# Will this change to a Trainium2 kernel pass its check?

The kernel runs 3 model parts in a row (siglip, confl, internlm) on the 8 cores of one Trainium2 chip. It is written with Tile and Bass and kept as a source tree under src/, which a build step joins into one file. The check builds it, runs it in the instruction-level simulator with the race detector on, and compares the outputs with a reference. The source before the change passes.

## The change

~~~diff
--- a/src/common/exchange.py
+++ b/src/common/exchange.py
@@ -10,4 +10,7 @@
     nc.gpsimd.remote_sem_update_broadcast(s.hello, s.sent, release=[])
 def sent(nc, s):
     nc.gpsimd.wait_ge(s.sent, 16 * s.sends)
+def window(nc, s):
+    sent(nc, s)
+    nc.gpsimd.nop().then_inc(s.window, 1)
 
--- a/src/common/sems.py
+++ b/src/common/sems.py
@@ -3,7 +3,7 @@
 vec_in1 vec_in2 vec_in3 qk_pe qk_dve qk_act v_pe
 v_act v_dve res_pe h1_act h1_dve vec_in cst_dve vec_pe vec_dve rot_pe rot_dve
 rot_act tab_pe tab_dve norm_in glu_pe glu_act glu_dve cv_pe cv_dve cv_tr
-cv_act nb_pe nb_dve ns_dve sent sent0 il_rms il_new il_pt norm_in2 y2_pe y2_act kt_pe kt_act il_pe il_dve il_act il_sq fold_dve il_fold
+cv_act window nb_pe nb_dve ns_dve sent sent0 il_rms il_new il_pt norm_in2 y2_pe y2_act kt_pe kt_act il_pe il_dve il_act il_sq fold_dve il_fold
 fold_pe fold_w fold_k hand_pe y_dve""".split()
 HALVES = ["own_pe", "own_dve", "own_act", "res_in"]
 REMOTE = ["gat0", "gat1", "sct00", "sct01", "sct10", "sct11", "conv", "yout0", "yout1", "yout2", "last", "free", "hello", "rms"]
--- a/src/common/warm.py
+++ b/src/common/warm.py
@@ -2,6 +2,9 @@
     zeros = a["sel"][:, 0, 16:17].broadcast_to([128, 512])
     for _ in range(n):
         nc.tensor.matmul(a.f32(bank), a["ident"][:, :], zeros, start=True, stop=True, skip_group_check=True)
+def shift(nc, a, n, bank):
+    for _ in range(n):
+        nc.tensor.matmul(a.f32(bank, 1), a["ident"][:, :], a["sel"][:, 0, 16:17], start=True, stop=True, skip_group_check=True)
 def table(nc, a, func, i):
     nc.scalar.activation(a["junk"][0:1, i : i + 1], a["ident32"][0:1, 0:1], func)
 
--- a/src/internlm/mix.py
+++ b/src/internlm/mix.py
@@ -35,10 +35,12 @@
                 last = b % n == n - 2 and i == 1
                 x = t.matmul(out[:, b % n : b % n + 2, :], a[f"v{part}"][:, c // 2, i, :], weights[:, b // 2, i, :, :], start=False, stop=last, skip_group_check=True)
         x.then_inc(s.il_pe, 1)
-        nc.vector.wait_ge(s.il_pe, 9 + half)
-        nc.vector.tensor_copy(a["mixI"][:, :, mine], ps.rearrange("p (g b) -> p g b", g=2)).then_inc(s.il_dve, 1)
+        eng, copy, sem = ((nc.vector, nc.vector.tensor_copy, s.il_dve), (nc.scalar, nc.scalar.copy, s.il_act))[half]
+        eng.wait_ge(s.il_pe, 9 + half)
+        copy(a["mixI"][:, :, mine], ps.rearrange("p (g b) -> p g b", g=2)).then_inc(sem, 1)
 def gather(nc, a, s):
-    nc.gpsimd.wait_ge(s.il_dve, 9)
+    nc.gpsimd.wait_ge(s.il_dve, 8)
+    nc.gpsimd.wait_ge(s.il_act, 6)
     exchange.gather(nc, s, a["hall0"][:, :, 0:256], a["mixI"][:, :, :].rearrange("p g b -> p (g b)"), s.gat[0])
 def project(nc, a, s, stream, arrived):
     t, ps = nc.tensor, a.f32(OUT, 256)
@@ -53,6 +55,6 @@
     x.then_inc(s.il_pe, 1)
     nc.vector.wait_ge(s.il_pe, 11)
     nc.vector.tensor_copy(a["y2o"][:, :], ps).then_inc(s.il_dve, 1)
-    nc.gpsimd.wait_ge(s.il_dve, 10)
+    nc.gpsimd.wait_ge(s.il_dve, 9)
     outputs.send_columns(nc, s, a["y2all"], a["y2o"][:, :], s.last)
 
--- a/src/prologue.py
+++ b/src/prologue.py
@@ -44,13 +44,13 @@
     cplan.load(nc, a, stream, ins, cplan.WO)
     cplan.load(nc, a, stream, ins, cplan.PW2)
     nc.sync.wait_ge(s.vec_pe, 4)
-    wait(s.gat[1], 2)
-    keys(0, 2)
+    nc.sync.wait_ge(s.window, 1)
+    keys(0, 3)
     wait(s.sct[0][1], 2)
-    keys(2, 3)
     cplan.load(nc, a, stream, ins, cplan.WQ)
+    keys(3, 4)
     wait(s.sct[1][1], 2)
-    keys(3, 5)
+    keys(4, 5)
     wait(s.sct[0][1], 3)
     keys(5, 7)
     wait(s.gat[1], 4)
--- a/src/schedule.py
+++ b/src/schedule.py
@@ -37,6 +37,7 @@
     warm(nc, a, 3, 2)
     schain.settle(nc, a, s, 1)
     own.launch(nc, a, s, 1, 0, 288)
+    exchange.window(nc, s)
     own.save(nc, a, s, 1, 0, 288)
     fold1()
     warm(nc, a, 7, 2)
@@ -171,9 +172,9 @@
         prologue.bulk(nc, a, s, stream, ins, pid)
         blocks(nc, a, s, stream, vs, vc, full)
         tail(nc, a, s, full)
+        own.rows(nc, a, s, 0, own.place(a, 0, 5, 256))
         mix.values(nc, a, s, stream)
         mix.gather(nc, a, s)
-        own.rows(nc, a, s, 0, own.place(a, 0, 5, 256))
         own.average(nc, a, s, 0, 5)
         chain.final(nc, a, s, 0, 5)
         nc.gpsimd.wait_ge(s.y_dve, 4)
--- a/src/siglip/attn.py
+++ b/src/siglip/attn.py
@@ -1,4 +1,5 @@
 from src.common import attention, gains, mlp
+from src.common.warm import shift
 from src.siglip import chain, ff, plan, qkv
 from src.siglip.config import D, DH
 def run(nc, a, s, stream):
@@ -6,6 +7,7 @@
     k = lambda hd: a["kT"][:, hd, :]
     v = lambda c, hd: a["V"][:, c, hd * DH : hd * DH + DH]
     mix = lambda hd, h: a["mixT"][0:DH, hd, h * 256 : h * 256 + 256]
+    shift(nc, a, 45, 1)
     for sem in (s.qk_dve, s.qk_act):
         nc.tensor.wait_ge(sem, 2)
     def fill():
~~~

## Review

The change moves a key load behind a new semaphore named window, moves half of a copy to the scalar engine and adds 45 matmuls. What order do the calls in src/schedule.py have around exchange.window?

~~~text
$ cat -n src/schedule.py | sed -n '1,80p'
1	from concourse import mybir
2	from src import prologue
3	from src.common import exchange, gains, mlp, outputs, own, plan, vectors
4	from src.common.arena import Arena
5	from src.common.exchange import ARRIVE
6	from src.common.sems import Sems
7	from src.common.stream import Stream
8	from src.common.warm import table, warm
9	from src.confl import attn, chain, conv, ff, tables
10	from src.confl import plan as cplan
11	from src.confl import qkv as cqkv
12	from src.internlm import keys, mix, scores, spread
13	from src.internlm import qkv as iqkv
14	from src.siglip import attn as sattn
15	from src.siglip import chain as schain
16	from src.siglip import ff as sff
17	from src.siglip import start
18	ACT = mybir.ActivationFunctionType
19	BF = mybir.dt.bfloat16
20	def blocks(nc, a, s, stream, vs, vc, full):
21	    S, C = (lambda n: a["vecS"][:, vs.col[n] :]), (lambda n: a["vecC"][:, vc.col[n] :])
22	    C1 = lambda n: C(n)[:, 0:1]
23	    key = lambda c: keys.chunk(nc, a, s, stream, c, (4, 7))
24	    got = lambda h, k, factor, seeded=False: chain.collect(nc, a, s, h, k, factor, seeded)
25	    take = lambda h: chain.handover(nc, a, s, h, 1, 288)
26	    go = lambda h, k: chain.settle(nc, a, s, h, k)
27	    out = lambda h, k: own.launch(nc, a, s, h, k, 256)
28	    keep = lambda h, k: own.save(nc, a, s, h, k, 256)
29	    sattn.run(nc, a, s, stream)
30	    table(nc, a, ACT.Gelu_apprx_tanh, 0)
31	    schain.settle(nc, a, s, 0)
32	    gains.add(nc, s, gains.M, (S("b_up")[:, 0:4], a.f32(7, 4)), (S("b_up")[0:26, 4:5], a.f32(7, 5)[0:26, 4:5]))
33	    own.launch(nc, a, s, 0, 0, 288)
34	    own.save(nc, a, s, 0, 0, 288)
35	    schain.collect(nc, a, s, 1)
36	    fold1 = ff.fold(nc, a, s, stream, "f1", gains.F1, 4, cplan.F1UP, C("b_f1up")[:, 0:4])
37	    warm(nc, a, 3, 2)
38	    schain.settle(nc, a, s, 1)
39	    own.launch(nc, a, s, 1, 0, 288)
40	    own.save(nc, a, s, 1, 0, 288)
41	    fold1()
42	    warm(nc, a, 7, 2)
43	    up_bias = S("b_up")[:, 0:5]
44	    sff.up(nc, a, s, stream, 0, up_bias, {})
45	    tables.loaded(nc, s, stream)
46	    tables.expand(nc, a, s, stream, a["taps"])
47	    cqkv.clear(nc, a, s)
48	    sff.down(nc, a, s, stream, 0, {})
49	    sff.up(nc, a, s, stream, 1, up_bias, {3: lambda: take(0), 4: lambda: go(0, 1)})
50	    sff.down(nc, a, s, stream, 1, {1: lambda: out(0, 1)})
51	    table(nc, a, ACT.Silu, 1)
52	    tables.turn(nc, a, s)
53	    warm(nc, a, 3, 4)
54	    up1 = lambda h, hooks: ff.up(nc, a, s, stream, h, "f1", 10 + 4 * h, 3, C("b_f1up"), cplan.F1UP, hooks)
55	    down1 = lambda h, hooks: ff.down(nc, a, s, stream, h, "f1", 10 + 4 * h, (24 + 4 * h, 20 + 4 * h, 4), cplan.F1DOWN, hooks)
56	    up1(0, {2: lambda: take(1), 3: lambda: go(1, 1)})
57	    down1(0, {0: lambda: out(1, 1)})
58	    nc.tensor.wait_ge(s.tab_dve, 3)
59	    key(0)
60	    cqkv.fold(nc, a, s, stream, C("b_q")[:, 0:3])
61	    nc.tensor.wait_ge(s.up_act, 14)
62	    warm(nc, a, 7, 0)
63	    up1(1, {2: lambda: got(0, 2, 0.5), 3: lambda: go(0, 2)})
64	    down1(1, {})
65	    nc.gpsimd.wait_ge(s.sct[1][1], ARRIVE * 3)
66	    out(0, 2)
67	    own.seed(nc, a, s, 1, 2, 256)
68	    key(1)
69	    got(1, 2, 0.5, True)
70	    go(1, 2)
71	    nc.tensor.wait_ge(s.kt_act, 4)
72	    warm(nc, a, 10, 0)
73	    cqkv.project(nc, a, s, stream, 0, 4, C1)
74	    out(1, 2)
75	    cqkv.rotate(nc, a, s, 0)
76	    warm(nc, a, 4, 5)
77	    cqkv.project(nc, a, s, stream, 1, 4, C1)
78	    table(nc, a, ACT.Exp, 2)
79	    cqkv.rotate(nc, a, s, 1)
80	    keep(1, 2)
~~~

Those lines show that own.launch and own.save stand at lines 39 and 40 with the new window call to come between them. What does the rest of src/schedule.py from line 160 show about own.rows and the last waits?

~~~text
$ cat -n src/schedule.py | sed -n '160,200p'
160	    for table in plan.tables():
161	        a.place(table)
162	    s, stream = Sems(tc), Stream(tc)
163	    vs, vc, vt = vectors.Vectors(), vectors.Vectors(), vectors.Vectors()
164	    rows = (outs[0], outs[1][0:256, :], outs[1][256:512, :])
165	    full = [nc.dram_tensor(f"full{i}", list(o.shape), BF) for i, o in enumerate(rows)]
166	    done = {(s.fin, 1): [full[0][:, :]], (s.fin1, 1): [full[2][:, :]], (s.fin3, 1): [full[1][:, :]], (s.fin2, 1): a.listed(None, range(8))}
167	    with tc.tile_critical(name="layers", done=done):
168	        pid = prologue.first(nc, a, s, stream, ins, vs, vc, vt)
169	        start.run(nc, a, s, stream, a["vecS"][:, vs.col["b_q"] :], lambda: prologue.first_columns(nc, a, s, vs), lambda: prologue.columns(nc, a, s, vs, vt, vc),
170	                  lambda: prologue.small(nc, a, s, stream, ins))
171	        prologue.bulk(nc, a, s, stream, ins, pid)
172	        blocks(nc, a, s, stream, vs, vc, full)
173	        tail(nc, a, s, full)
174	        mix.values(nc, a, s, stream)
175	        mix.gather(nc, a, s)
176	        own.rows(nc, a, s, 0, own.place(a, 0, 5, 256))
177	        own.average(nc, a, s, 0, 5)
178	        chain.final(nc, a, s, 0, 5)
179	        nc.gpsimd.wait_ge(s.y_dve, 4)
180	        outputs.send(nc, s, s.yout2, (full[1], a["y1_0"][:, :], 0))
181	        outputs.arrived(nc.scalar, s.yout2, 1)
182	        nc.scalar.nop().then_inc(s.fin3, 1)
183	        mix.project(nc, a, s, stream, 7)
184	        outputs.arrived(nc.sync, s.yout0, 2)
185	        nc.sync.nop().then_inc(s.fin, 1)
186	        exchange.sent(nc, s)
187	        nc.gpsimd.wait_ge(s.sent0, outputs.ENGINES.bit_count() * 5)
188	        nc.gpsimd.wait_ge(s.hello, 16)
189	        outputs.arrived(nc.gpsimd, s.last, 1)
190	        nc.gpsimd.nop().then_inc(s.fin2, 1)
191	    for i in (0, 2, 1):
192	        outputs.store(nc.sync, rows[i], full[i], pid < 1)
193	    nc.sync.dma_start(out=outs[2][:, :], in_=a["y2all"][:, :, :].rearrange("p q w -> p (q w)"), cond=pid < 1)
~~~

Line 176 places own.rows at own.place with h 0, k 5 and width 256, and what that does was not shown there. Which engines, banks and semaphores does src/common/own.py name in rows, place, average and launch?

~~~text
$ cat -n src/common/own.py | sed -n '1,80p'
1	from concourse import mybir
2	from src.common import exchange
3	from src.common.exchange import ARRIVE
4	from src.common.rsqrt import rsqrt1
5	ALU = mybir.AluOpType
6	BANK = 5
7	BIAS = (0, 1, 4, 5, 6, 7)
8	DIRECT = ((0, 3, 4), (0, 2, 3, 4, 5))
9	HALVED = (2, 5)
10	def place(a, h, k, W):
11	    if k < 0:
12	        return a.f32(h, W)
13	    return a.f32(BANK + h, W) if k in DIRECT[h] else a["xown"][:, h, 0:W]
14	def ones(a, h, k):
15	    return (a["selh"], a["selgh"]) if k in DIRECT[h] and k in HALVED else (a["sel"], a["selg"])
16	def stat(a, h):
17	    return a.bank[BANK + h][:, 500:502]
18	def epsilon(nc, a, h, k, first):
19	    return nc.tensor.matmul(stat(a, h), a["ones1"][:, :], a["eps"][:, int(k > 0), :], start=first, stop=False, skip_group_check=True)
20	def seed(nc, a, s, h, k, W):
21	    t, ps, direct = nc.tensor, a.f32(BANK + h, W), k in DIRECT[h]
22	    t.wait_ge(s.own_dve[h], 2 * k + 2)
23	    t.wait_ge(s.own_act[h], sum(j < k for j in DIRECT[h]))
24	    if direct:
25	        t.matmul(ps, a["ident32"][:, :], a["xown"][:, h, 0:W], start=True, stop=False, skip_group_check=True)
26	    epsilon(nc, a, h, k, not direct)
27	    t.matmul(ps, ones(a, h, k)[1][:, :], a["brow"][:, BIAS[k], 0:W], start=False, stop=False, skip_group_check=True)
28	def total(nc, a, s, h, k, W):
29	    t, ps, recv, sel = nc.tensor, a.f32(BANK + h, W), a[f"recv{h}"], ones(a, h, k)[0]
30	    for u in range(2):
31	        t.wait_ge(s.sct[h][u], ARRIVE * (k + 1))
32	        for g in range(4):
33	            i = t.matmul(ps[32 * g : 32 * g + 32, :], sel[:, u, :], recv[:, u, g * W : g * W + W], start=False, stop=u == 1, skip_group_check=True)
34	    i.then_inc(s.own_pe[h], 1)
35	def add(nc, a, s, h, k, W, factor):
36	    v, x = nc.vector, a["xown"][:, h, 0:W]
37	    v.drain()
38	    v.wait_ge(s.own_pe[h], 2 * k + 2)
39	    if k not in DIRECT[h]:
40	        v.scalar_tensor_tensor(x, a.f32(BANK + h, W), factor, x, ALU.mult, ALU.add)
41	        v.drain()
42	def update(nc, a, s, h, k, W, factor=1.0):
43	    add(nc, a, s, h, k, W, factor)
44	    rows(nc, a, s, h, place(a, h, k, W))
45	def rows(nc, a, s, h, x):
46	    v, st, mv = nc.vector, a["st"][:, h, :], a["mv"][:, h, :]
47	    v.bn_stats(st, x)
48	    v.drain()
49	    v.bn_aggr(mv, st)
50	    v.drain()
51	    v.scalar_tensor_tensor(mv[:, 1:2], mv[:, 0:1], mv[:, 0:1], mv[:, 1:2], ALU.mult, ALU.add).then_inc(s.own_dve[h], 1)
52	def average(nc, a, s, h, k):
53	    nc.tensor.wait_ge(s.own_dve[h], 2 * k + 3)
54	    nc.tensor.matmul(stat(a, h), a["gsum"][:, :], a["mv"][:, h, :], start=False, stop=True, skip_group_check=True).then_inc(s.own_pe[h], 1)
55	def moments(nc, a, s, h, k):
56	    v, ps, tot = nc.vector, stat(a, h), a["tot"][:, h, :]
57	    v.wait_ge(s.own_pe[h], 2 * k + 3)
58	    v.tensor_scalar(tot[:, 2:3], ps[:, 0:1], ps[:, 0:1], ps[:, 1:2], ALU.mult, ALU.subtract)
59	    return ps[:, 0:1], rsqrt1(v, tot[:, 2:3], a["nw"][:, h, :])
60	def normalize(nc, a, s, h, k, W):
61	    mean, r = moments(nc, a, s, h, k)
62	    nc.vector.drain()
63	    nc.vector.tensor_scalar(a[f"xn{h}"][:, 0:W], place(a, h, k, W), mean, r, ALU.subtract, ALU.mult)
64	    turn(nc, a, s, h, W)
65	def turn(nc, a, s, h, W):
66	    v, xn, K = nc.vector, a[f"xn{h}"][:, 0:W], W // 32
67	    v.drain()
68	    v.transpose(a[f"hsend{h}"][:, 0:W].rearrange("p (c t) -> p c t", c=K), xn.rearrange("p (q c) -> p c q", c=K)).then_inc(s.own_dve[h], 1)
69	def save(nc, a, s, h, k, W):
70	    nc.scalar.wait_ge(s.own_dve[h], 2 * k + 4)
71	    nc.scalar.copy(a["xown"][:, h, 0:W], place(a, h, k, W)).then_inc(s.own_act[h], 1)
72	def launch(nc, a, s, h, k, W, hold=True):
73	    nc.gpsimd.wait_ge(s.own_dve[h], 2 * k + 4)
74	    exchange.gather(nc, s, a[f"hall{h}"][:, :, 0:W], a[f"hsend{h}"][:, 0:W], s.gat[h])
75	    if hold:
76	        exchange.sent(nc, s)
~~~

Lines 166 to 190 give the final waits. What do the loads and waits of the bulk prologue in src/prologue.py order on the sync queue?

~~~text
$ cat -n src/prologue.py | sed -n '1,80p'
1	from src.common import consts, exchange, gains, vectors
2	from src.common.exchange import ARRIVE
3	from src.confl import plan as cplan
4	from src.internlm import plan as iplan
5	from src.siglip import entry, qkv
6	from src.siglip import plan as splan
7	def first(nc, a, s, stream, ins, vs, vc, vt):
8	    pid = nc.scalar.partition_id()
9	    entry.load(nc, a, s, ins, pid)
10	    splan.vectors(vs, ins)
11	    vectors.load(nc.sync, vs, a["rowS"], s.vec_in, slice(splan.FIRST))
12	    splan.load(nc, a, stream, ins)
13	    consts.make(nc, a, s)
14	    exchange.prepare(nc, s)
15	    cplan.vectors(vc, vt, ins)
16	    iplan.vectors(vc, vt, ins)
17	    cplan.vectors_pid(vc, ins, pid)
18	    vectors.load(nc.sync, vs, a["rowS"], s.vec_in1, slice(splan.FIRST, None))
19	    vectors.load(nc.sync, vt, a["rowT"], s.vec_in3)
20	    vectors.load(nc.sync, vc, a["rowC"], s.vec_in2, slice(-cplan.PIDS))
21	    vectors.load(nc.scalar, vc, a["rowC"], s.vec_in2, slice(-cplan.PIDS, None))
22	    here = nc.sync.partition_id()
23	    nc.tensor.wait_ge(s.con_dve, 1)
24	    return here
25	def first_columns(nc, a, s, vs):
26	    ps = a.f32(7, vs.w)
27	    vectors.columns(nc, a, vs, a["rowS"], ps, (s.vec_in, 16 * splan.FIRST), s.vec_pe, slice(0, 18))
28	    nc.scalar.wait_ge(s.vec_pe, 1)
29	    nc.scalar.copy(a["biasA"][:, :], ps[:, 0:9])
30	    nc.scalar.copy(a["gainA"][:, :], ps[:, 9:18]).then_inc(s.col_act, 1)
31	def small(nc, a, s, stream, ins):
32	    for eng in (nc.scalar, nc.gpsimd):
33	        eng.wait_ge(s.gat[1], ARRIVE)
34	    gains.load(nc.gpsimd, a, s, ins)
35	    splan.load_rows(nc, a, stream, ins)
36	    cplan.load_rows(nc, a, stream, ins)
37	def bulk(nc, a, s, stream, ins, pid):
38	    wait = lambda sem, n: nc.sync.wait_ge(sem, ARRIVE * n)
39	    keys = lambda *r: iplan.keys(nc.sync, a, stream, ins, range(*r))
40	    values = lambda *r: iplan.values(nc.sync, a, stream, ins, range(*r))
41	    wait(s.gat[1], 1)
42	    splan.load_rest(nc, a, s, stream, ins)
43	    cplan.load_first(nc, a, stream, ins)
44	    cplan.load(nc, a, stream, ins, cplan.WO)
45	    cplan.load(nc, a, stream, ins, cplan.PW2)
46	    nc.sync.wait_ge(s.vec_pe, 4)
47	    wait(s.gat[1], 2)
48	    keys(0, 2)
49	    wait(s.sct[0][1], 2)
50	    keys(2, 3)
51	    cplan.load(nc, a, stream, ins, cplan.WQ)
52	    wait(s.sct[1][1], 2)
53	    keys(3, 5)
54	    wait(s.sct[0][1], 3)
55	    keys(5, 7)
56	    wait(s.gat[1], 4)
57	    cplan.load_gated(nc, a, s, ins, pid)
58	    iplan.weights(nc.sync, a, stream, ins)
59	    values(0, 2)
60	    cplan.load_norm(nc, a, s, ins)
61	    wait(s.gat[1], 5)
62	    cplan.load_last(nc.sync, a, stream, ins, cplan.F2UP)
63	    values(2, 3)
64	    wait(s.conv, 1)
65	    cplan.load_last(nc.sync, a, stream, ins, cplan.F2DOWN)
66	    wait(s.sct[1][1], 5)
67	    iplan.last(nc.sync, a, stream, ins)
68	    wait(s.gat[0], 6)
69	    values(3, 4)
70	    wait(s.sct[1][1], 6)
71	    keys(7, 8)
72	    wait(s.gat[1], 7)
73	    values(4, 8)
74	def columns(nc, a, s, vs, vt, vc):
75	    ps = a.f32(7, vs.w)
76	    nc.tensor.wait_ge(s.col_act, 1)
77	    vectors.columns(nc, a, vs, a["rowS"], ps, (s.vec_in1, 16 * (len(vs.loads) - splan.FIRST)), s.vec_pe, slice(18, None))
78	    vectors.keep(nc, ps, a["vecS"][:, 0 : vs.w], (s.vec_pe, 2), s.vec_dve)
79	    for i, (vec, row, sem, out) in enumerate(((vt, "rowT", s.vec_in3, "taps"), (vc, "rowC", s.vec_in2, "vecC"))):
80	        ps = a.f32((2, 4)[i], vec.w)
~~~

The prologue waited on gat[1] and sct counts before keys; the tile placement stands open. What tile names does src/internlm/plan.py give to the key loads and the values?

~~~text
$ cat -n src/internlm/plan.py | sed -n '1,80p'
1	KEY = range(40, 48)
2	VAL = range(50, 58)
3	W = range(60, 66)
4	WO = 66
5	KB, KQ, VB = 16, 8, 32
6	def vectors(vec, row, ins):
7	    for t in range(2):
8	        vec.add(f"ilm_g{t}", ins["internlm_g_a"][1024 * t : 1024 * t + 1024], 8)
9	    for n in ("cos", "sin"):
10	        row.add(n, ins[f"internlm_{n}"][0, :], starts=(0, 64))
11	def keys(eng, a, stream, ins, chunks):
12	    src = ins["internlm_k_past"].rearrange("(c b) k (q r) e -> c (b k q) (r e)", b=KB, q=KQ)
13	    for c in chunks:
14	        stream.load(eng, KEY[c], a["kTc"][:, KB * c : KB * c + KB, :].rearrange("p b e -> p (b e)"), src[c, :, :])
15	def values(eng, a, stream, ins, chunks):
16	    for c in chunks:
17	        src = ins["internlm_v_past"][KB * c : KB * c + KB].rearrange("(n z) k (p x) e -> z p (n k) (x e)", z=2, x=2)
18	        part, lo = divmod(KB * c, VB)
19	        for z in range(2):
20	            out = a[f"v{part}"][64 * z : 64 * z + 64, lo // 2 : lo // 2 + KB // 2, :, :].rearrange("p n x e -> p n (x e)")
21	            stream.load(eng, VAL[c] + 100 * (1 - z), out, src[z])
22	def weights(eng, a, stream, ins):
23	    for i, n in enumerate("qkv"):
24	        for t in range(2):
25	            src = ins[f"internlm_w_{n}"][1024 * t : 1024 * t + 1024, :].rearrange("(p c) n -> p c n", c=8)
26	            stream.load(eng, W[2 * i + t], a[f"iw_{n}"][:, 8 * t : 8 * t + 8, :], src)
27	def last(eng, a, stream, ins):
28	    stream.load(eng, WO, a["iw_o"][:, :, :], ins["internlm_w_o"].rearrange("(k p) n -> p k n", p=128))
~~~

The key tile offsets are still unread. Where does src/common/plan.py place the slab tables and which tiles share bytes with the keys?

~~~text
$ cat -n src/common/plan.py | sed -n '1,80p'
1	from concourse import mybir
2	BF, F = mybir.dt.bfloat16, mybir.dt.float32
3	SLAB = 208896
4	def chain(o, end, *items):
5	    out = {}
6	    for name, dtype, *shape in items:
7	        n = 4 if dtype == F else 2
8	        for s in shape[1:]:
9	            n *= s
10	        out[name] = (o, shape, dtype)
11	        o += -(-n // 32) * 32
12	    assert o <= end, (items[0][0], o, end)
13	    return out
14	def constants():
15	    yield chain(0, 2176, ("ident", BF, 128, 128), ("sel", BF, 128, 2, 32), ("gsum", F, 128, 128), ("selg", BF, 4, 128),
16	                ("perm", BF, 128, 128), ("fold", F, 128, 32), ("ident32", F, 128, 128), ("junk", F, 128, 8), ("ones", F, 128, 1), ("parity", F, 128, 2))
17	    yield chain(208352, 208896, ("ones1", F, 1, 128), ("eps", F, 1, 2, 2))
18	    yield chain(2176, 11072, ("biasA", BF, 128, 9), ("gainA", F, 128, 9), ("vecS", F, 128, 64),
19	                ("vecC", F, 128, 64), ("taps", F, 128, 17), ("brow", BF, 4, 8, 288), ("qkvb", F, 128, 6))
20	def owner():
21	    both = lambda name, dtype, n: ((name + "0", dtype, 128, n), (name + "1", dtype, 128, n))
22	    yield chain(11072, 22528, ("xown", F, 128, 2, 288), *both("xn", BF, 288), *both("tmp", F, 288),
23	                *both("hsend", BF, 288), ("st", F, 128, 2, 6), ("mv", F, 128, 2, 2), ("tot", F, 128, 2, 4), ("nw", F, 128, 2, 8),
24	                *both("y0_", BF, 288), *both("y1_", BF, 256), ("y2", BF, 128, 256),
25	                ("selh", BF, 128, 2, 32), ("selgh", BF, 4, 128))
26	def exchange():
27	    both = lambda name, *shape: ((name + "0", BF, *shape), (name + "1", BF, *shape))
28	    yield chain(22528, 55296, *both("hall", 128, 8, 288), *both("part", 128, 2, 1152), *both("recv", 128, 2, 1152), *both("hid", 128, 5, 256))
29	    yield chain(50176, 55296, ("y2all", BF, 128, 8, 256))
30	    yield chain(31744, 40960, ("h1", BF, 128, 9, 512))
31	    yield chain(50176, 55296, ("x64", BF, 64, 1152))
32	def scratch():
33	    yield chain(55296, 67776, ("qT", BF, 128, 2, 512), ("kT", BF, 128, 2, 512), ("V", BF, 128, 4, 144), ("P", BF, 128, 3, 512),
34	                ("PT", BF, 128, 2, 512), ("mixT", BF, 128, 2, 512), ("sm", F, 128, 4, 4))
35	    yield chain(55296, 67776, ("rowS", BF, 1, 5632))
36	    yield chain(67776, 86272, ("cs", BF, 128, 2, 4, 32), ("cexp", BF, 128, 8, 128), ("cosT", BF, 128, 512), ("sinT", BF, 128, 512),
37	                ("swap", BF, 128, 128), ("diag", BF, 128, 15, 128), ("uT", BF, 128, 526), ("qraw", BF, 128, 512), ("kraw", BF, 128, 512),
38	                ("vraw", BF, 128, 2, 256), ("rt", F, 128, 2, 256), ("sig", F, 128, 2, 256), ("cst", F, 128, 4, 6), ("cmv", F, 128, 4, 2),
39	                ("csq", F, 128, 2, 4), ("ctot", F, 128, 2, 4), ("cstall", F, 128, 8, 8), ("cn", BF, 128, 4, 128))
40	    yield chain(68288, 70336, ("inverse", BF, 128, 3, 128))
41	    yield chain(67776, 86272, ("it1", F, 128, 256), ("it2", F, 128, 128), ("rot", F, 128, 128), ("prod", F, 128, 256), ("vT", BF, 128, 128),
42	                ("vN", BF, 128, 128), ("qI", BF, 128, 128, 2), ("sT", F, 128, 256), ("im", F, 128, 6), ("isum", F, 128, 10),
43	                ("iP", F, 128, 2, 129), ("iPz", BF, 128, 2, 2, 2, 64), ("idiag", BF, 128, 2, 128), ("iPT", BF, 128, 2, 64, 2, 2), ("mixI", BF, 128, 2, 128), ("y2o", BF, 128, 256),
44	                ("rms1", F, 128, 1), ("rms", F, 128, 1), ("rscale", F, 128, 1))
45	def weights():
46	    yield chain(86272, 94464, ("normL", BF, 128, 2, 256), ("gcol", BF, 128, 41), ("bcol", BF, 128, 41), ("gain", F, 128, 41))
47	    yield chain(94880, 128480, ("sw_qkv", BF, 128, 3, 9, 144), ("sw_o", BF, 128, 2, 1152), ("sw_up", BF, 128, 9, 538), ("sw_down", BF, 128, 5, 1152))
48	    yield chain(94464, 102656, ("v0", BF, 128, 16, 2, 128))
49	    yield chain(102656, 110848, ("v1", BF, 128, 16, 2, 128))
50	    yield chain(112096, 128480, ("v2", BF, 128, 16, 2, 128), ("v3", BF, 128, 16, 2, 128))
51	    yield chain(128480, 175584, ("cw_f1up", BF, 128, 8, 512), ("cw_f1down", BF, 128, 4, 1024), ("cw_qkv", BF, 128, 3, 8, 128), ("cw_o", BF, 128, 1, 1024),
52	                ("cw_pw1", BF, 128, 2, 8, 128), ("cw_pw2", BF, 128, 1, 1024), ("cw_f2up", BF, 128, 8, 512), ("cw_f2down", BF, 128, 4, 1024))
53	    yield chain(128480, 144864, ("iw_q", BF, 128, 16, 256), ("iw_k", BF, 128, 16, 128), ("iw_v", BF, 128, 16, 128))
54	    yield chain(144864, 153056, ("iw_o", BF, 128, 16, 256))
55	    yield chain(175584, SLAB, ("kTc", BF, 128, 128, 128))
56	    yield chain(191968, 208352, ("rowT", BF, 1, 2048), ("sg_qkv", BF, 128, 3, 9, 144))
57	    yield chain(191968, 201664, ("sg_up", BF, 128, 9, 538))
58	    yield chain(175584, 191968, ("rowC", BF, 1, 4096))
59	def tables():
60	    for part in (constants, owner, exchange, scratch, weights):
61	        yield from part()
~~~

Plan lines 55 to 58 place kTc at 175584, with rowC at the same byte and rowT, sg_qkv and sg_up from 191968; chunk size by plan line 5 and line 14 is 16 times 128 times 2, so 4096 bytes. Which banks do the lines of src/siglip/qkv.py write and read?

~~~text
$ cat -n src/siglip/qkv.py | sed -n '1,80p'
1	from concourse import mybir
2	from src.common import tokens
3	from src.common.exchange import ARRIVE
4	from src.siglip import plan
5	from src.siglip.config import DH, HEADS, K, QKV, SCALE
6	ALU = mybir.AluOpType
7	ACT = mybir.ActivationFunctionType
8	BANKS = (4, 7, 5, 6)
9	V = (2, 4)
10	def clear(nc, a, s):
11	    for n in ("sw_o", "qT", "kT", "mixT"):
12	        x = nc.gpsimd.memset(a[n][64:128, :, :], 0.0)
13	        n in ("sw_o", "mixT") and x.then_inc(s.zero, 1)
14	FOLD = 3
15	def fold(nc, a, s, stream, part):
16	    t, w, ps, bias = nc.tensor, a["sw_qkv"], a.f32(FOLD, 6), a["biasA"]
17	    t.wait_ge(s.col_act, 1)
18	    t.wait_ge(*stream.at(plan.WQ + part))
19	    for hd in range(HEADS):
20	        out = ps[0:DH, 2 * part + hd : 2 * part + hd + 1]
21	        for c in range(K):
22	            x = t.matmul(out, w[:, part, c, hd * DH : hd * DH + DH], bias[:, c : c + 1], start=c == 0, stop=c == K - 1, skip_group_check=True)
23	    part == 2 and x.then_inc(s.fold_pe, 1)
24	def scale(nc, a, s, stream, i):
25	    nc.vector.wait_ge(s.col_act, 1)
26	    nc.vector.wait_ge(*stream.at(plan.WQ + i))
27	    gain = a["gainA"][:, :].unsqueeze(2).broadcast_to([128, K, QKV])
28	    nc.vector.tensor_tensor(a["sg_qkv"][:, i, :, :], a["sw_qkv"][:, i, :, :], gain, ALU.mult).then_inc(s.fold_w, 1)
29	def scale_k(nc, a, s, stream):
30	    nc.scalar.wait_ge(s.col_act, 1)
31	    nc.scalar.wait_ge(*stream.at(plan.WK))
32	    for c in range(K):
33	        x = nc.scalar.activation(a["sg_qkv"][:, 1, c, :], a["sw_qkv"][:, 1, c, :], ACT.Copy, scale=a["gainA"][:, c : c + 1])
34	    x.then_inc(s.fold_k, 1)
35	def biases(nc, a, s, cols):
36	    nc.vector.wait_ge(s.fold_pe, 1)
37	    nc.vector.tensor_tensor(a["qkvb"][0:DH, :], a.f32(FOLD, 6)[0:DH, :], cols[0:DH, 0:6], ALU.add).then_inc(s.fold_dve, 1)
38	def keys(nc, a, s, h, parts):
39	    t, hall, w = nc.tensor, a[f"hall{h}"], a["sg_qkv"]
40	    t.wait_ge(s.gat[h], ARRIVE)
41	    for g in parts:
42	        i, hd = g // 2, g % 2
43	        t.wait_ge(*((s.fold_w, 1), (s.fold_k, 1))[i])
44	        if g == 3 and h == 0:
45	            t.wait_ge(s.own_dve[1], 2)
46	        if h and not i:
47	            t.wait_ge(s.qk_dve, hd + 1)
48	        ps = a.f32(BANKS[g])[0:DH, h * 256 : h * 256 + 256]
49	        for c in range(K):
50	            x = t.matmul(ps, w[:, i, c, hd * DH : hd * DH + DH], tokens.half(hall, c), start=c == 0, stop=c == K - 1, skip_group_check=True)
51	        x.then_inc(s.qk_pe, 1)
52	def keep_q(nc, a, s, h):
53	    nc.vector.wait_ge(s.zero, 2)
54	    nc.vector.wait_ge(s.fold_dve, 1)
55	    cols = slice(h * 256, h * 256 + 256)
56	    for hd in range(HEADS):
57	        nc.vector.wait_ge(s.qk_pe, 6 * h + hd + 1)
58	        ps, b = a.f32(BANKS[hd])[0:DH, cols], a["qkvb"][0:DH, hd : hd + 1]
59	        nc.vector.tensor_scalar(a["qT"][0:DH, hd, cols], ps, b, SCALE, ALU.add, ALU.mult).then_inc(s.qk_dve, 1)
60	def keep_k(nc, a, s):
61	    nc.scalar.wait_ge(s.zero, 2)
62	    nc.scalar.wait_ge(s.fold_dve, 1)
63	    for hd in range(HEADS):
64	        nc.scalar.wait_ge(s.qk_pe, 5 + hd)
65	        ps, b = a.f32(BANKS[2 + hd])[0:DH, :], a["qkvb"][0:DH, 2 + hd : 3 + hd]
66	        nc.scalar.activation(a["kT"][0:DH, hd, :], ps, ACT.Identity, bias=b).then_inc(s.qk_act, 1)
67	def order(nc, a, s, h):
68	    eng, sem = ((nc.scalar, s.h1_act), (nc.vector, s.h1_dve))[h]
69	    out = a["h1"][:, :, h * 256 : h * 256 + 256].rearrange("p c (u r i) -> p c u r i", u=2, r=8)
70	    src = a[f"hall{h}"][:, :, :].rearrange("p r (c u i) -> p c u r i", u=2, i=16)
71	    eng.wait_ge(s.gat[h], ARRIVE)
72	    (eng.tensor_copy if h else eng.copy)(out, src).then_inc(sem, 1)
73	def values(nc, a, s, u):
74	    t, h1, w, ps = nc.tensor, a["h1"], a["sg_qkv"], a.f32(V[u % 2], QKV)
75	    t.wait_ge(s.fold_w, 2)
76	    u % 2 or t.wait_ge(s.h1_dve if u else s.h1_act, 1)
77	    if u > 1:
78	        t.wait_ge((s.v_act, s.v_dve)[u % 2], 1)
79	    for c in range(K):
80	        x = t.matmul(ps, h1[:, c, u * 128 : u * 128 + 128], w[:, 2, c, :], start=c == 0, stop=c == K - 1)
~~~

The order ahead of sattn.run runs through start.run at line 169 of src/schedule.py, which is unseen. Which calls in src/siglip/start.py use bank 1 before the attention begins?

~~~text
$ cat -n src/siglip/start.py | sed -n '1,60p'
1	from src.common import own
2	from src.siglip import entry, qkv
3	from src.siglip.config import W
4	def run(nc, a, s, stream, cols, columns, finish, small):
5	    for h in range(2):
6	        entry.statistics(nc, a, s, h)
7	    for h in range(2):
8	        own.average(nc, a, s, h, -1)
9	    columns()
10	    for h in range(2):
11	        entry.settle(nc, a, s, h)
12	        own.launch(nc, a, s, h, -1, W, h == 0)
13	    qkv.clear(nc, a, s)
14	    qkv.scale_k(nc, a, s, stream)
15	    for part in range(3):
16	        qkv.fold(nc, a, s, stream, part)
17	    qkv.scale(nc, a, s, stream, 0)
18	    finish()
19	    qkv.scale(nc, a, s, stream, 2)
20	    entry.residual(nc, a)
21	    qkv.biases(nc, a, s, cols)
22	    qkv.keys(nc, a, s, 0, range(4))
23	    qkv.order(nc, a, s, 0)
24	    small()
25	    qkv.keep_q(nc, a, s, 0)
26	    qkv.keys(nc, a, s, 1, (2, 3))
27	    qkv.keep_k(nc, a, s)
28	    qkv.order(nc, a, s, 1)
~~~

Start lines 7 to 28 put entry.residual between scale of part 2 and biases, and own line 12 maps k below 0 to bank h, so bank 1 may hold the entry data. What does src/siglip/entry.py read from bank 1?

~~~text
$ cat -n src/siglip/entry.py | sed -n '1,70p'
1	from concourse import bass
2	from src.common import own
3	from src.siglip.config import W
4	def load(nc, a, s, ins, pid):
5	    for t in range(4):
6	        src = ins["siglip_x"][bass.ds(pid * 16 + 128 * t, 16), :]
7	        nc.scalar.dma_start(out=a["x64"][16 * t : 16 * t + 16, :], in_=src).then_inc(s.res_in[t // 2], 16)
8	def statistics(nc, a, s, h):
9	    r = slice(32 * h, 32 * h + 32)
10	    nc.tensor.wait_ge(s.res_in[h], 32)
11	    for g in range(4):
12	        i = nc.tensor.matmul(a.f32(h, W)[32 * g : 32 * g + 32, :], a["ident"][r, r], a["x64"][r, W * g : W * g + W], start=True, stop=True, skip_group_check=True)
13	    own.epsilon(nc, a, h, -1, True)
14	    i.then_inc(s.res_pe, 1)
15	    nc.vector.wait_ge(s.res_pe, h + 1)
16	    own.rows(nc, a, s, h, a.f32(h, W))
17	def settle(nc, a, s, h):
18	    own.normalize(nc, a, s, h, -1, W)
19	def residual(nc, a):
20	    for h in range(2):
21	        nc.vector.tensor_copy(a["xown"][:, h, 0:W], a.f32(h, W))
~~~

The tensor and vector order around bank 1 decides the shift hazard, and columns in src/prologue.py continues past line 80. What do lines 74 to 110 show about the banks and waits of columns, including vec_dve?

~~~text
$ cat -n src/prologue.py | sed -n '74,110p'
74	def columns(nc, a, s, vs, vt, vc):
75	    ps = a.f32(7, vs.w)
76	    nc.tensor.wait_ge(s.col_act, 1)
77	    vectors.columns(nc, a, vs, a["rowS"], ps, (s.vec_in1, 16 * (len(vs.loads) - splan.FIRST)), s.vec_pe, slice(18, None))
78	    vectors.keep(nc, ps, a["vecS"][:, 0 : vs.w], (s.vec_pe, 2), s.vec_dve)
79	    for i, (vec, row, sem, out) in enumerate(((vt, "rowT", s.vec_in3, "taps"), (vc, "rowC", s.vec_in2, "vecC"))):
80	        ps = a.f32((2, 4)[i], vec.w)
81	        vectors.columns(nc, a, vec, a[row], ps, (sem, 16 * len(vec.loads)), s.vec_pe)
82	        vectors.keep(nc, ps, a[out][:, 0 : vec.w], (s.vec_pe, 3 + i), s.vec_dve)
83	    for eng in (nc.scalar, nc.vector, nc.tensor):
84	        eng.wait_ge(s.vec_dve, 3)
~~~

Entry line 21 reads f32(1, W) on the vector engine, while the waits read so far on the tensor queue (qkv lines 40 to 45, prologue line 84) all precede or miss that read. The vec_dve count of prologue line 84 is reached through vectors.keep, whose engine was not seen. Which engine and waits do src/common/vectors.py lines give for columns and keep?

~~~text
$ cat -n src/common/vectors.py | sed -n '1,40p'
1	class Vectors:
2	    def __init__(self):
3	        self.n, self.w, self.col, self.loads, self.cuts = 0, 0, {}, [], []
4	    def add(self, name, ap, k=1, blocks=1, starts=(0,)):
5	        n = ap.shape[0]
6	        self.col[name] = self.w
7	        self.loads.append((self.n, n, ap))
8	        for b in range(blocks):
9	            m = n // blocks
10	            for c in range(k):
11	                self.cuts += [(self.w, self.n + b * m + c, m // k, k, p) for p in starts]
12	                self.w += 1
13	        self.n += n
14	def load(eng, vec, row, sem, part=slice(None)):
15	    for lo, n, ap in vec.loads[part]:
16	        eng.dma_start(out=row[:, lo : lo + n], in_=ap.rearrange("(r n) -> r n", r=1)).then_inc(sem, 16)
17	def columns(nc, a, vec, row, ps, loaded, sem, part=slice(None)):
18	    t, one = nc.tensor, a["ident"][0:1, 0:1]
19	    if not part.start:
20	        t.matmul(ps, a["ident"][:, :], a["sel"][:, 0, 16:17].broadcast_to([128, vec.w]), start=True, stop=True, skip_group_check=True)
21	    t.wait_ge(*loaded)
22	    for w, lo, n, k, p in vec.cuts[part]:
23	        x = t.matmul(ps[p : p + n, w : w + 1], row[:, lo : lo + (n - 1) * k + 1 : k], one, start=True, stop=True, skip_group_check=True)
24	    x.then_inc(sem, 1)
25	def keep(nc, ps, out, ready, sem):
26	    nc.vector.wait_ge(*ready)
27	    nc.vector.tensor_copy(out, ps).then_inc(sem, 1)
28	def spread(eng, out, ap, sem):
29	    W = out.shape[1]
30	    for g in range(4):
31	        row = ap[g * W : g * W + W].rearrange("(r w) -> r w", r=1)
32	        eng.dma_start(out=out[32 * g : 32 * g + 32, :], in_=row.broadcast_to([32, W])).then_inc(sem, 16)
~~~

Entry line 3 imports W from src/siglip/config.py, whose value decides how many columns of bank 1 the residual read takes. Which value does that file give to W?

~~~text
$ grep -rnE 'W\b' src/siglip/config.py
1:D, K, W = 1152, 9, 288
~~~

Config line 1 gives W as 288, so entry line 21 reads columns 0 to 287 of bank 1. Does the check on the changed kernel report the shift against entry.residual?

## Verdict

1. The change adds 45 matmuls to bank 1, column 0, ahead of the qk waits (attn.py 9-10), loads keys earlier, moves own.rows and gives half of mixI to the scalar engine.
2. Keys: chunks are 4096 bytes. rowC takes 175584 to 183776, under chunks 0 and 1; its reads precede vec_pe 4 (vectors.py 24, prologue.py 46). Chunks 2 and 3 end at 191968, and rowT, sg_qkv and sg_up lie from there; chunk 4 keeps its sct[1][1] wait.
3. Bank 1: entry.residual copies f32(1, 288) on the vector engine (entry.py 21), called at start.py 20, before keep_q. Previously the qk_dve 2 wait on the tensor queue put bank 1 writes behind it. The shift now stands before that wait. Among the waits left ahead of it are vec_dve 3 (prologue.py 84) and fold_w 1, fold_k, own_dve[1] 2 and gat (qkv.py 40-45). The vector increments among them precede the residual, so nothing orders the read and the write.
4. This weighs most: a data race on bank 1. The detector's exact rule was not read.

Forecast: data race.

## The check

~~~text
tile_stack_siglip_confl_internlm.py: 42 modules, 1671 lines
E   concourse.bass_interp.WorkerRaceCondition: Worker process crashed during simulation: 1 (exit code 1), 2 (exit code 1), 3 (exit code 1), 4 (exit code 1), 5 (exit code 1), 6 (exit code 1), 7 (exit code 1), 8 (exit code 1)
E   Worker 1 raised bass_rust.PsumBankConflict: PSUM bank conflict (core 0): PE WRITE(bank1) and the earlier DVE READ(bank1) both use PSUM bank 1, partitions 0-31, and nothing orders them: the earlier instruction is DVE instruction #48 and engine PE is only synchronized with DVE instructions through #45. Two engines may not access one 2048-byte PSUM bank within the same 32-partition quadrant at the same time, reads included and whether or not their bytes overlap (here partitions 0-127 on DVE and 0-127 on PE): the bank is one single-ported RAM per partition and the hardware does not arbitrate. On trn2 the NEFF runs to completion and NRT reports TRAINIUM_NC_ERROR_TYPE_PSUM_COLLISION (NRT_EXEC_COMPLETED_WITH_ERR, code 1004), a colliding read can return corrupted data and a colliding Activation or DVE write is mostly dropped; measured for every pairing of a PE write, an Activation read or write and a DVE read or write in one block, clean across quadrants and across banks. Order the two with a semaphore wait, or put them on different banks. (neuron-cc's scheduler fences such pairs, in a p
E   Prior Instruction I-521 : DVE TensorCopy out=[dt.float32@timed_kernel/xown_113_set+288:[[576, 128], [1, 288]]] in=[dt.float32@bank1_set:[[512, 128], [1, 288]]]  layer=timed_kernel
E   Current Instruction I-730 :  PE Matmult out=[dt.float32@bank1_set:[[512, 128], [1, 1]]] in=[dt.bfloat16@timed_kernel/sel_95_set+16:[[64, 128], [1, 1]], dt.bfloat16@timed_kernel/ident_94_set:[[128, 128], [1, 128]]] start_tensor_calc=True stop_tensor_calc=True tile_size=(128, 128) tile_position=(0, 0)  layer=timed_kernel
E   Prior READ AP: PhysicalAccessPattern(ap=[[512, 128], [1, 288]], offset=0, dtype=dt.float32, dynamic_ap_info=None, memref='bank1', memsetref='bank1_set', shape_register=None, bass_ap=None)
E   Current WRITE AP: PhysicalAccessPattern(ap=[[512, 128], [1, 1]], offset=0, dtype=dt.float32, dynamic_ap_info=None, memref='bank1', memsetref='bank1_set', shape_register=None, bass_ap=None)
E   Prior Instruction Traceback:
E     File "test_sim_stack_siglip_confl_internlm.py", line 1161, in test_tile_stack_siglip_confl_internlm
E       _rtest()
E     File "test_sim_stack_siglip_confl_internlm.py", line 867, in test_tile_stack_siglip_confl_internlm
E       _ret = tile_stack_siglip_confl_internlm_kernel(tc, ins, outs)
E     File "src/main.py:6, in tile_stack_siglip_confl_internlm_kernel
E       schedule__run(tc, ins, outs)
E     File "src/schedule.py:170, in schedule__run
E       siglip_start__run(nc, a, s, stream, a["vecS"][:, vs.col["b_q"] :], lambda: prologue__first_columns(nc, a, s, vs), lambda: prologue__columns(nc, a, s, vs, vt, vc),
E     File "src/siglip/start.py:20, in siglip_start__run
E       siglip_entry__residual(nc, a)
E     File "src/siglip/entry.py:21, in siglip_entry__residual
E       nc.vector.tensor_copy(a["xown"][:, h, 0:siglip_config__W], a.f32(h, siglip_config__W))
E   Current Instruction Traceback:
E     File "test_sim_stack_siglip_confl_internlm.py", line 1161, in test_tile_stack_siglip_confl_internlm
E       _rtest()
E     File "test_sim_stack_siglip_confl_internlm.py", line 867, in test_tile_stack_siglip_confl_internlm
E       _ret = tile_stack_siglip_confl_internlm_kernel(tc, ins, outs)
E     File "src/main.py:6, in tile_stack_siglip_confl_internlm_kernel
E       schedule__run(tc, ins, outs)
E     File "src/schedule.py:173, in schedule__run
E       schedule__blocks(nc, a, s, stream, vs, vc, full)
E     File "src/schedule.py:29, in schedule__blocks
E       siglip_attn__run(nc, a, s, stream)
E     File "src/siglip/attn.py:10, in siglip_attn__run
E       common_warm__shift(nc, a, 45, 1)
E     File "src/common/warm.py:7, in common_warm__shift
E       nc.tensor.matmul(a.f32(bank, 1), a["ident"][:, :], a["sel"][:, 0, 16:17], start=True, stop=True, skip_group_check=True)
E   (The other workers' errors are in this exception's `raised`, and on stderr.)
1 failed
~~~

## Finding the cause

The check reports a PSUM bank conflict: PE wrote bank 1 in warm.py line 7 while the DVE read of entry.py line 21 was unordered. Which lines of src/siglip name a bank, so that a bank free of open readers at the shift can be found?

~~~text
$ grep -rnE 'f32\(|b16\(|\.bank|BANK|FOLD|V\[|banks' src/siglip
src/siglip/ff.py:11:    gains.bias(nc, a, s, gains.M, a.f32(7, 5), columns(a["sw_up"]), [(m, FF[m]) for m in parts], done)
src/siglip/attn.py:37:    return mlp.steps(nc, a, s, h, (6 * h, 4 * h, 2 * h), D, lhs, [128, 128], a["sw_o"], ready, stream.at(plan.WO), (1, 4), banks=(2, 3, 0, 1))
src/siglip/qkv.py:8:BANKS = (4, 7, 5, 6)
src/siglip/qkv.py:14:FOLD = 3
src/siglip/qkv.py:16:    t, w, ps, bias = nc.tensor, a["sw_qkv"], a.f32(FOLD, 6), a["biasA"]
src/siglip/qkv.py:37:    nc.vector.tensor_tensor(a["qkvb"][0:DH, :], a.f32(FOLD, 6)[0:DH, :], cols[0:DH, 0:6], ALU.add).then_inc(s.fold_dve, 1)
src/siglip/qkv.py:48:        ps = a.f32(BANKS[g])[0:DH, h * 256 : h * 256 + 256]
src/siglip/qkv.py:58:        ps, b = a.f32(BANKS[hd])[0:DH, cols], a["qkvb"][0:DH, hd : hd + 1]
src/siglip/qkv.py:65:        ps, b = a.f32(BANKS[2 + hd])[0:DH, :], a["qkvb"][0:DH, 2 + hd : 3 + hd]
src/siglip/qkv.py:74:    t, h1, w, ps = nc.tensor, a["h1"], a["sg_qkv"], a.f32(V[u % 2], QKV)
src/siglip/entry.py:12:        i = nc.tensor.matmul(a.f32(h, W)[32 * g : 32 * g + 32, :], a["ident"][r, r], a["x64"][r, W * g : W * g + W], start=True, stop=True, skip_group_check=True)
src/siglip/entry.py:16:    own.rows(nc, a, s, h, a.f32(h, W))
src/siglip/entry.py:21:        nc.vector.tensor_copy(a["xown"][:, h, 0:W], a.f32(h, W))
~~~

The shared code may also use bank 2 early. Which lines of src/common name banks or accesses to PSUM, including attention and consts?

~~~text
$ grep -rnE 'f32\(|b16\(|\.bank|BANK|SCORES|banks|psum' src/common
src/common/warm.py:4:        nc.tensor.matmul(a.f32(bank), a["ident"][:, :], zeros, start=True, stop=True, skip_group_check=True)
src/common/warm.py:7:        nc.tensor.matmul(a.f32(bank, 1), a["ident"][:, :], a["sel"][:, 0, 16:17], start=True, stop=True, skip_group_check=True)
src/common/arena.py:5:BANKS = 8
src/common/arena.py:12:        self.bank = [nc.alloc_psum_tensor(f"bank{i}", [128, 512], F32) for i in range(BANKS)]
src/common/arena.py:19:    def listed(self, names, banks, without=()):
src/common/arena.py:21:        return [self.t[n][(slice(None),) * len(self.t[n].shape)] for n in names] + [self.bank[b][:, :] for b in banks]
src/common/arena.py:24:    def f32(self, i, n=512):
src/common/arena.py:25:        return self.bank[i][:, 0:n]
src/common/arena.py:26:    def b16(self, i, n=1024):
src/common/arena.py:27:        return self.bank[i][:, :].bitcast(BF16)[:, 0:n]
src/common/mlp.py:10:        ps = a.f32((n + m) % 2, 256)
src/common/mlp.py:25:def steps(nc, a, s, h, n, D, lhs, sizes, w, ready, loaded, dve=(), later=None, banks=(2, 3)):
src/common/mlp.py:33:        bank = banks[(n[0] + q) % len(banks)]
src/common/mlp.py:35:        ps, on_dve = a.f32(bank, cols), q in dve
src/common/own.py:6:BANK = 5
src/common/own.py:12:        return a.f32(h, W)
src/common/own.py:13:    return a.f32(BANK + h, W) if k in DIRECT[h] else a["xown"][:, h, 0:W]
src/common/own.py:17:    return a.bank[BANK + h][:, 500:502]
src/common/own.py:21:    t, ps, direct = nc.tensor, a.f32(BANK + h, W), k in DIRECT[h]
src/common/own.py:29:    t, ps, recv, sel = nc.tensor, a.f32(BANK + h, W), a[f"recv{h}"], ones(a, h, k)[0]
src/common/own.py:40:        v.scalar_tensor_tensor(x, a.f32(BANK + h, W), factor, x, ALU.mult, ALU.add)
src/common/attention.py:6:SCORES = (0, 1, 3)
src/common/attention.py:11:    nc.tensor.matmul(a.f32(SCORES[i % 3]), q(i % 2, i // 2), k(i % 2), start=True, stop=True).then_inc(s.at_s, 1)
src/common/attention.py:14:    nc.vector.tensor_reduce(a["sm"][:, i % 4, 0:1], a.f32(SCORES[i % 3]), AX.X, ALU.max, negate=True).then_inc(s.at_m, 1)
src/common/attention.py:20:    nc.scalar.activation(a["P"][:, i % 3, :], a.f32(SCORES[i % 3]), ACT.Exp, bias=sm[:, 0:1], accum_out=sm[:, 1:2]).then_inc(s.at_e, 1)
src/common/attention.py:35:    t, P, ps = nc.tensor, a["P"][:, i % 3, :], a.f32(5 + i % 2)
src/common/attention.py:46:    nc.scalar.copy(a["PT"][:, i % 2, :], a.f32(5 + i % 2)).then_inc(s.at_c, 1)
src/common/attention.py:49:    return a.bank[PV[i // 4][i % 2]][lo : lo + dh, col : col + 256]
~~~

A wait of the tensor queue on a vector increment after the residual is another cure. Which lines of the whole of src increment or wait on fold_dve, and is qkv.py line 37 the sole increment?

~~~text
$ grep -rnE 'fold_dve|vec_dve' src
src/prologue.py:78:    vectors.keep(nc, ps, a["vecS"][:, 0 : vs.w], (s.vec_pe, 2), s.vec_dve)
src/prologue.py:82:        vectors.keep(nc, ps, a[out][:, 0 : vec.w], (s.vec_pe, 3 + i), s.vec_dve)
src/prologue.py:84:        eng.wait_ge(s.vec_dve, 3)
src/common/sems.py:4:v_act v_dve res_pe h1_act h1_dve vec_in cst_dve vec_pe vec_dve rot_pe rot_dve
src/common/sems.py:6:cv_act window nb_pe nb_dve ns_dve sent sent0 il_rms il_new il_pt norm_in2 y2_pe y2_act kt_pe kt_act il_pe il_dve il_act il_sq fold_dve il_fold
src/siglip/qkv.py:37:    nc.vector.tensor_tensor(a["qkvb"][0:DH, :], a.f32(FOLD, 6)[0:DH, :], cols[0:DH, 0:6], ALU.add).then_inc(s.fold_dve, 1)
src/siglip/qkv.py:54:    nc.vector.wait_ge(s.fold_dve, 1)
src/siglip/qkv.py:62:    nc.scalar.wait_ge(s.fold_dve, 1)
~~~

The printed output shows the message of worker 1 and says that the others are on stderr. Which messages of the workers in check.log name a pair of instructions on bank 1?

~~~text
$ grep -rnE 'PsumBankConflict|RaceCondition:|SemaphoreRace' check.log
462:E   concourse.bass_interp.WorkerRaceCondition: Worker process crashed during simulation: 1 (exit code 1), 2 (exit code 1), 3 (exit code 1), 4 (exit code 1), 5 (exit code 1), 6 (exit code 1), 7 (exit code 1), 8 (exit code 1)
463:E   Worker 1 raised bass_rust.PsumBankConflict: PSUM bank conflict (core 0): PE WRITE(bank1) and the earlier DVE READ(bank1) both use PSUM bank 1, partitions 0-31, and nothing orders them: the earlier instruction is DVE instruction #48 and engine PE is only synchronized with DVE instructions through #45. Two engine
~~~

The grep of check.log prints one worker's message, that of worker 1, which names PE against DVE instruction #48 on bank 1; it does not show the others' messages. The fold_dve grep shows one increment, qkv.py line 37. Bank 2 is read by the keep of taps at prologue lines 80 to 82, which gives vec_dve 2 and so is covered by the later vec_dve 3 wait of line 84. Does the kernel pass with the shift on bank 2?

The message names PE WRITE(bank1), the matmul of shift (warm.py line 7) called at attn.py line 10, against DVE instruction #48, the copy of bank 1 in entry.residual (entry.py line 21, called at start.py line 20). PE knows DVE only through #45. The shift line of the change was put ahead of the qk_dve wait that had kept bank 1 writes behind that copy. Among the waits that remain before it, vec_dve 3 (prologue.py line 84), fold_w 1 and own_dve[1] 2 (qkv.py lines 43 to 45) are met by vector instructions that precede the copy. Bank 2 instead was last read by the copy of taps, vec_dve 2, which the vec_dve 3 wait covers; its next writer that was read, values (qkv.py line 74), is on PE too.

~~~diff
--- a/src/siglip/attn.py
+++ b/src/siglip/attn.py
@@ -7,7 +7,7 @@
     k = lambda hd: a["kT"][:, hd, :]
     v = lambda c, hd: a["V"][:, c, hd * DH : hd * DH + DH]
     mix = lambda hd, h: a["mixT"][0:DH, hd, h * 256 : h * 256 + 256]
-    shift(nc, a, 45, 1)
+    shift(nc, a, 45, 2)
     for sem in (s.qk_dve, s.qk_act):
         nc.tensor.wait_ge(sem, 2)
     def fill():
~~~

The conflict on bank 1 should be gone, since the shift writes bank 2, whose earlier DVE read is ordered by vec_dve 3. The key loads, the scalar half of mixI and the moved own.rows raised no hazard in the lines read, so the kernel likely passes.

~~~text
tile_stack_siglip_confl_internlm.py: 42 modules, 1671 lines
Relative error of output 0 in the simulator: 3.753e-03
Relative error of output 1 in the simulator: 5.231e-03
Relative error of output 2 in the simulator: 6.570e-03
1 passed
~~~

## Why

The change calls shift (src/common/warm.py) in src/siglip/attn.py ahead of the tensor queue's wait for qk_dve 2. Its matmuls write column 0 of PSUM bank 1, which entry.residual (src/siglip/entry.py line 21) reads in columns 0 to 287 on the vector engine. keep_q, which increments qk_dve, follows that copy on the vector engine. The check reported PsumBankConflict on this pair: the copy is DVE instruction #48, and PE was synchronized with DVE only through #45. Changing only the shift's bank from 1 to 2, whose taps copy the vec_dve 3 wait covers, made the check pass; no run moved the shift behind the qk_dve wait.

In these runs, the tensor writes failed on a bank whose earlier vector copy no preceding tensor wait covered, and held on a bank whose earlier vector copy was covered.

Read before the verdict: src/schedule.py:1-80, src/schedule.py:160-200, src/common/own.py:1-80, src/prologue.py:1-80, src/internlm/plan.py:1-80, src/common/plan.py:1-80, src/siglip/qkv.py:1-80, src/siglip/start.py:1-60, src/siglip/entry.py:1-70, src/prologue.py:74-110, src/common/vectors.py:1-40.
